# Will this change to a Trainium2 kernel pass its check?

The kernel runs 3 model parts in a row (wan, longf, mobilellm) on the 8 cores of one Trainium2 chip. It is written with Tile and Bass and kept as a source tree under src/, which a build step joins into one file. The check builds it, runs it in the instruction-level simulator with the race detector on, and compares the outputs with a reference. The source before the change passes.

## The change

~~~diff
--- a/src/common/arena.py
+++ b/src/common/arena.py
@@ -1,6 +1,6 @@
 from src.common.base import BF, F32, U8, nbytes
 ARENA_BYTES = 206 * 1024
-RING_SLOTS, SLOT_BYTES = 18, 6144
+RING_SLOTS, SLOT_BYTES = 20, 6144
 PAD = 64
 FAR = 5
 def round_up(n):
--- a/src/common/attend.py
+++ b/src/common/attend.py
@@ -14,12 +14,13 @@
 def columns_of(k):
     return k.shape[1] if len(k.shape) == 2 else k.shape[1] * k.shape[2]
 class Attend:
-    def __init__(self, kit, s, units, wide, out_bank, heat=(), refill=(None, None), banks=(0, 1, 2), step=None):
+    def __init__(self, kit, s, units, tag, out_bank, heat=(), refill=(None, None), banks=(0, 1, 2), step=None):
+        wide = tag == "wide"
         self.banks, self.step = banks, step or (lambda n, place: None)
         self.back = 2 if wide else len(banks)
         self.refill = refill
         self.kit, self.s, self.units, self.wide, self.out_bank, self.heat = kit, s, units, wide, out_bank, heat
-        self.probs, self.turns = (kit.sb[name + "_wide" * wide] for name in ("prob", "prob_t"))
+        self.probs, self.turns = kit.sb[f"prob_{tag}"], kit.sb[f"prob_t_{tag}"]
         self.scored, self.topped, self.exped, self.ready, self.turned, self.emptied, self.mixed = ({} for _ in range(7))
         self.freed = {}
     def score_banks(self, n):
--- a/src/common/exchange.py
+++ b/src/common/exchange.py
@@ -6,7 +6,7 @@
 STREAMS = 3
 SLOTS = 32
 @contextmanager
-def broadcast(kit, pairs, kind, pattern):
+def broadcast(kit, pairs, kind, pattern, block=False):
     kit.turn += 1
     outs = [dst for dst, _ in pairs]
     sems = SLOTS if kit.turn == 1 else len(pairs)
@@ -15,9 +15,9 @@
         words = [pattern] * len(pairs) if isinstance(pattern, str) else pattern
         incs = [cc.remote_dma_broadcast_einops(dst, src, remote_sem=sem, **{kind: word}) for (dst, src), sem, word in zip(pairs, cc.sems, words)]
         for dst, sem, inc in zip(outs, cc.sems, incs):
-            cc.wait_inc(sem, inc, acquire=[dst])
-def gather(kit, pairs, pattern):
-    return broadcast(kit, pairs, "repeat", pattern)
+            cc.wait_inc(sem, inc, acquire=[dst], block_collective=block)
+def gather(kit, pairs, pattern, block=False):
+    return broadcast(kit, pairs, "repeat", pattern, block)
 def scatter(kit, pairs, pattern):
     return broadcast(kit, pairs, "rearrange", pattern)
 @contextmanager
--- a/src/longf/attend.py
+++ b/src/longf/attend.py
@@ -31,7 +31,7 @@
             kit.nc.scalar.preload_act_table_set(EXP_SET)
             parts = Parts(kit, s)
             parts.begin()
-            pipe = Attend(kit, s, [unit(kit, parts, n) for n in range(len(UNITS))], False, lambda n: bank_of(UNITS[n][0]), banks=(0, 1), step=parts.step)
+            pipe = Attend(kit, s, [unit(kit, parts, n) for n in range(len(UNITS))], "l", lambda n: bank_of(UNITS[n][0]), banks=(0, 1), step=parts.step)
             pipe.run()
             parts.finish()
             pipe.finish(sb["l_q"], sb["l_k"], sb["l_v"], sb["upper"], sb["lower"])
--- a/src/longf/down.py
+++ b/src/longf/down.py
@@ -128,7 +128,7 @@
     d.turn()
     s.finish(s.dve, sb["y1x"], sb["l_yx"], sb["l_zs"], sb["l_zn"], sb["l_x1"], sb["l_x2"], sb["l_st"], sb["l_vecs"], sb["m_ys"], sb["ones_sq"])
     s.finish(s.act, sb["y1"], sb["l_zs"], sb["l_zn"], sb["l_x1"], sb["l_x2"], sb["l_st"], sb["l_vecs"], sb["eps5"], sb["eps6"], sb["l_hid"])
-    s.finish(pe, sb["l_hid"], sb["l_zs"], sb["m_ys"], sb["l_yx"], sb["ident"], sb["ones_sq"], sb["heat"], *kit.ps)
+    s.finish(pe, sb["l_hid"], sb["l_zs"], sb["m_ys"], sb["l_yx"], sb["ident"], sb["ones_sq"], *kit.ps)
 def rows_of(kit, whole, r):
     at = 128 + C.MAIN * r
     return [(whole[at:at + C.MAIN, :], kit.sb["y1"][:]), (whole[EXTRA * r:EXTRA * r + EXTRA, :], kit.sb["y1x"][:])]
--- a/src/longf/enter.py
+++ b/src/longf/enter.py
@@ -2,6 +2,7 @@
 from src.common.exchange import gather
 from src.common.lines import section
 from src.longf import config as C
+from src.wan import config as W, down
 def load(kit, s, engine):
     sb, ins, pid = kit.sb, kit.ins, kit.pid_sp
     rows, brow = sb["l_rows"], sb["l_brow"]
@@ -51,23 +52,35 @@
                 dve.did(nc.vector.tensor_tensor(out=total[0:1, 14:15], in0=total[0:1, 6:7], in1=sb["l_bsum"][:, 0, 0:1], op=ALU.subtract))
                 dve.after(dve)
         s.finish(dve, sb["l_ws"], sb["l_bsum"], total, ones)
-def hand_over(kit, ahead):
-    nc, sb = kit.nc, kit.sb
+def turn_own(kit, s, j, ready, line):
+    nc, sb, p = kit.nc, kit.sb, kit.bank16(6 + j)[:, 0:384]
+    s.pe.after(s.dve, ready)
+    for f in range(3):
+        last = nc.tensor.transpose(p[:, 128 * f:128 * f + 128], sb["y0_lo"][:, (3 * j + f) * 128:(3 * j + f + 1) * 128], sb["ident"][:])
+    line.after(s.pe, s.pe.did(last))
+    src, out = p.rearrange("p (f t s) -> p f t s", f=3, t=2), sb["l_xs"][:, 3 * j:3 * j + 3, :]
+    for lo, hi, at, n in ((0, C.MAIN, 0, 32), (C.MAIN, C.OWN, 32, 8)):
+        to, frm = out[:, :, lo:hi].rearrange("p f (t s) -> p f t s", t=2), src[:, :, :, at:at + n]
+        line.did(line.engine.activation(to, frm, ACT.Copy) if line is s.act else line.engine.tensor_copy(to, frm))
+    s.touch(line, 6 + j)
+    s.finish(line, sb["l_xs"])
+def hand_over(kit):
+    sb = kit.sb
     flat = lambda x, dims: x[:].rearrange(f"{dims} f u -> {dims} (f u)")
     with gather(kit, [(flat(sb["l_x"], "p r"), flat(sb["l_xs"], "p"))], "R p f -> S p R f"):
         with section(kit, "longf hand-over") as s:
-            y0 = sb["y0_lo"]
-            ahead(s)
-            for j in range(2):
-                p = kit.bank16(6 + j)[:, 0:384]
-                for f in range(3 * j, 3 * j + 3):
-                    last = nc.tensor.transpose(p[:, (f - 3 * j) * 128:(f - 3 * j + 1) * 128], y0[:, f * 128:(f + 1) * 128], sb["ident"][:])
-                line = s.act if j else s.dve
-                line.after(s.pe, s.pe.did(last))
-                src, out = p.rearrange("p (f t s) -> p f t s", f=3, t=2), sb["l_xs"][:, 3 * j:3 * j + 3, :]
-                for lo, hi, at, n in ((0, C.MAIN, 0, 32), (C.MAIN, C.OWN, 32, 8)):
-                    to, frm = out[:, :, lo:hi].rearrange("p f (t s) -> p f t s", t=2), src[:, :, :, at:at + n]
-                    line.did(line.engine.activation(to, frm, ACT.Copy) if line is s.act else line.engine.tensor_copy(to, frm))
-                s.finish(line, sb["l_xs"], kit.ps[3])
-            s.finish(s.pe, y0, sb["ident"])
+            own = down.Own(kit, s, 0)
+            own.part(0, 0, W.HT)
+            own.part(1, 0, 12)
+            own.add(0)
+            own.empty(0)
+            own.part(1, 12, W.HT)
+            own.add(1)
+            own.empty(1)
+            own.drop(hold=True)
+            turn_own(kit, s, 0, own.emptied[0], s.act)
+            down.ahead(kit, s)
+            turn_own(kit, s, 1, own.emptied[1], s.dve)
+            own.finish()
+            s.finish(s.pe, sb["y0_lo"])
 
--- a/src/longf/output.py
+++ b/src/longf/output.py
@@ -1,9 +1,10 @@
 from src.common.base import ACT, ALU, RSQRT_SET
 from src.common.norms import rsqrt_once
-from src.common.warm import warm
 from src.longf import config as C
 from src.longf.norm import add_up, affine, affine_block, divide, minus_mean, over, row
+from src.wan import config as W, down
 PIECES = ((0, 3), (3, 5), (5, 6))
+LATE = (4, 8)
 def piece(kit, p):
     lo, hi = PIECES[p]
     return kit.bank(p)[:, 0:C.OWN * (hi - lo)].rearrange("p (f u) -> p f u", u=C.OWN)
@@ -15,10 +16,11 @@
     views = [s.weights(f"l_o{i}") for i in range(2)]
     one, sums, ends = sb["ones_sq"][0:1, 0:C.OWN], kit.bank(3)[:, 0:C.OWN], []
     add_up(kit, sums, lambda j: sb["l_xs"][:, j, :], range(C.KT), last=None)
+    for j in range(C.KT):
+        mm(block(kit, j), lhsT=sb["ident"][:], rhs=sb["l_xs"][:, j, :], start=j in (lo for lo, _ in PIECES), stop=False, skip_group_check=True)
     for part in range(2):
         mm(sums, lhsT=sb["l_bsum"][:, part, :], rhs=one, start=False, stop=False)
     for j in range(C.KT):
-        mm(block(kit, j), lhsT=sb["ident"][:], rhs=sb["l_xs"][:, j, :], start=j in (lo for lo, _ in PIECES), stop=False, skip_group_check=True)
         mm(block(kit, j), lhsT=sb["l_brow"][:, 128 * j:128 * j + 128], rhs=one, start=False, stop=False, skip_group_check=True)
     for part in range(2):
         for k in range(C.GROUPS):
@@ -33,10 +35,14 @@
 def run(kit, s):
     nc, sb, pe, dve, act = kit.nc, kit.sb, s.pe, s.dve, s.act
     nc.scalar.preload_act_table_set(RSQRT_SET)
+    own = down.Own(kit, s, 1)
+    own.part(0, 0, W.HT)
+    own.add(0)
+    own.empty(0)
+    own.part(1, 0, LATE[0])
     summed, ends = matmuls(kit, s)
-    s.drop("l_o0", hold=True)
-    s.drop("l_o1", hold=True)
-    s.refill(upto="m_up3")
+    own.part(1, *LATE)
+    s.keep(*own.names)
     x, squares, total = sb["l_x1"], sb["l_zs"], kit.bank(4)[:, 0:C.OWN]
     dve.after(pe, summed)
     minus_mean(kit, s, kit.bank(3)[:, 0:C.OWN], C.D)
@@ -47,15 +53,20 @@
         pe.after(act, act.did(nc.scalar.activation(squares[:, 1, lo:hi, :], x[:, lo:hi, :], ACT.Square)))
         last = add_up(kit, total, lambda j: squares[:, 1, j, :], range(lo, hi))
     act.after(pe, pe.did(last))
-    warm(kit, s, 5, 6)
+    own.part(1, LATE[1], W.HT)
+    own.add(1)
+    own.drop(("l_qkv", "l_o0", "l_o1"), hold=True)
+    s.refill(upto="m_up3")
     dve.after(act, rsqrt_once(s, row(kit, "rstd"), total, "eps5", 1.0 / C.D))
     divided = divide(kit, s, x, 0)
     divide(kit, s, x, 1)
     ready = affine(kit, s, lambda j: sb[f"l_x1t{j // 3}"][:, j % 3, :], 44, divided)
+    own.empty(1)
+    own.finish()
     dve.did(nc.vector.tensor_tensor(out=x[:], in0=x[:], in1=over(row(kit, "rstd"), C.KT), op=ALU.mult))
     dve.after(dve)
     for j in range(C.KT):
         affine_block(kit, s, x[:, j, :], x[:, j, :], 44 + j, 69 + j)
     s.finish(pe, sb["l_mix_all"], sb["l_xs"], sb["l_ws"], sb["l_bsum"], sb["l_brow"])
-    return ready
+    return ready, {6 + c: (dve, own.emptied[c]) for c in range(2)}
 
--- a/src/longf/plan.py
+++ b/src/longf/plan.py
@@ -7,7 +7,7 @@
     ("l_ws", [128, 2, KT, 128], BF, "w_down", "l_down"), ("l_bsum", [1, 2, 128], BF, "w_down", "l_down"),
     ("l_xs", [128, KT, OWN], BF, "w_down", "l_down"), ("l_x", [128, 8, KT, OWN], BF, "w_down", "l_attn"), ("l_xt", [128, KT, T], BF, "l_qkv", "l_attn"),
     ("l_q", [128, T], BF, "l_qkv", "l_attn"), ("l_k", [128, T], BF, "l_qkv", "l_attn"), ("l_v", [128, TILES, 128], BF, "l_qkv", "l_attn"),
-    ("prob", [128, 3, 512], BF, "l_qkv", "m_attn"), ("prob_t", [128, 3, 512], BF, "l_qkv", "m_attn"), ("l_mix", [128, T], BF, "l_qkv", "l_o"), ("l_mix_all", [128, 8, OWN], BF, "l_qkv", "l_o"),
+    ("prob_l", [128, 3, 512], BF, "l_qkv", "l_attn"), ("prob_t_l", [128, 3, 512], BF, "l_qkv", "l_attn"), ("l_mix", [128, T], BF, "l_qkv", "l_o"), ("l_mix_all", [128, 8, OWN], BF, "l_qkv", "l_o"),
     ("l_x1", [128, KT, OWN], F32, "l_o", "l_down"), ("l_x2", [128, KT, OWN], F32, "l_o", "l_down"), ("l_st", [128, 4, OWN], F32, "l_o", "l_down"),
     ("l_zs", [128, 2, KT, OWN], BF, "l_o", "l_down"), ("l_zn", [128, KT, OWN], BF, "l_o", "l_down"),
     *((f"l_x1t{j}", [128, 3, OWN], BF, "l_o", "l_down") for j in range(2)), ("l_hid", [128, HT, OWN], BF, "l_o", "l_down"),
--- a/src/longf/up.py
+++ b/src/longf/up.py
@@ -1,6 +1,6 @@
 from src.common.base import ACT
 from src.longf import config as C
-def run(kit, s, ready):
+def run(kit, s, ready, taken):
     nc, sb, pe, act, done = kit.nc, kit.sb, s.pe, s.act, {}
     for m in range(C.HT):
         if m % 4 == 0:
@@ -8,6 +8,8 @@
         p = kit.bank(m % 8)[:, 0:C.OWN]
         if m >= 8:
             pe.after(act, done[m - 8])
+        elif m in taken:
+            pe.after(*taken[m])
         for f in range(C.KT):
             if m == 0 and f % 3 == 0:
                 pe.after(*ready[f // 3])
--- a/src/longf/weights.py
+++ b/src/longf/weights.py
@@ -11,6 +11,6 @@
     w = rows(ins["longf_w_o"][:, :])
     out += [block("l_o0", w[:, 0:4, :], (4, D)), block("l_o1", w[:, 4:6, :], (2, D))]
     out += [block(f"l_up{i}", rows(ins["longf_w_up"][:, 512 * i:512 * i + 512]), (KT, 512)) for i in range(6)]
-    out += [block(f"l_down{i}", rows(ins["longf_w_down"][512 * i:512 * i + 512, :]), (4, D)) for i in range(6)]
+    out += [block(f"l_down{i}", rows(ins["longf_w_down"][512 * i:512 * i + 512, :]), (4, D), True) for i in range(6)]
     return out
 
--- a/src/mobilellm/attend.py
+++ b/src/mobilellm/attend.py
@@ -43,7 +43,7 @@
         with section(kit, "mobilellm attention") as s:
             tiles = Tiles(kit, s)
             tiles.begin()
-            pipe = Attend(kit, s, [unit(kit, s, tiles, n) for n in range(len(UNITS))], False, lambda n: UNITS[n][1], [(2, 1)] * 2, banks=(0, 1), step=tiles.step)
+            pipe = Attend(kit, s, [unit(kit, s, tiles, n) for n in range(len(UNITS))], "m", lambda n: UNITS[n][1], [(2, 1)] * 2, banks=(0, 1), step=tiles.step)
             pipe.run()
             tiles.finish()
             pipe.finish(sb["m_qk"], sb["m_raw"], sb["lower"])
--- a/src/mobilellm/enter.py
+++ b/src/mobilellm/enter.py
@@ -14,7 +14,7 @@
     s.finish(s.dve, sb["m_cos"], sb["m_sin"], sb["m_cos2"], sb["m_sin2"])
 def spread(kit):
     flat = lambda x, dims: x[:].rearrange(f"{dims} f u -> {dims} (f u)")
-    return gather(kit, [(flat(kit.sb["m_yt"], "p r"), flat(kit.sb["m_ys"], "p")), (kit.sb["m_r_all"][:], kit.sb["m_rs"][:])], ("R p f -> S p R f", "R p f -> S (R p) f"))
+    return gather(kit, [(flat(kit.sb["m_yt"], "p r"), flat(kit.sb["m_ys"], "p")), (kit.sb["m_r_all"][:], kit.sb["m_rs"][:])], ("R p f -> S p R f", "R p f -> S (R p) f"), True)
 def fold_attention(kit, s):
     sb = kit.sb
     w = s.weights("m_qkv", s.dve)
--- a/src/mobilellm/plan.py
+++ b/src/mobilellm/plan.py
@@ -9,6 +9,7 @@
     ("m_rs", [1, OWN], F32, "l_o", "m_in"), ("m_r_all", [8, OWN], F32, "l_down", "m_attn"), ("m_rstd", [128, 4], F32, "m_qkv", "m_attn"),
     ("m_xt", [128, 6, T], BF, "m_qkv", "m_attn"), ("m_yo", [128, BLOCKS, 128], BF, "m_qkv", "m_o"),
     ("m_ra", [128, 2, 256], BF, "m_qkv", "m_attn"), ("m_rb", [128, 2, 256], BF, "m_qkv", "m_attn"), ("m_rot", [128, 4, 6, 64], BF, "m_qkv", "m_attn"),
+    ("prob_m", [128, 3, 512], BF, "m_qkv", "m_attn"), ("prob_t_m", [128, 3, 512], BF, "m_qkv", "m_attn"),
     ("m_qk", [128, 4, 3, 128], BF, "m_qkv", "m_attn"),
     ("m_raw", [128, 4, 320], BF, "m_qkv", "m_attn"),
     ("m_mix_a", [128, 4, 128], BF, "m_qkv", "m_o"), ("m_mix_b", [64, 4, 128], BF, "m_qkv", "m_o"),
--- a/src/schedule.py
+++ b/src/schedule.py
@@ -65,43 +65,39 @@
         m_enter.load(kit, s, nc.sync)
     up.run(kit)
     down.send(kit, 0)
+    l_enter.vectors(kit)
     l_enter.row_sums(kit)
-    down.keep_own(kit, 0)
-    l_enter.vectors(kit)
-    l_enter.hand_over(kit, lambda s: down.ahead(kit, s))
+    l_enter.hand_over(kit)
     down.send(kit, 1)
-    return collect_half(kit, 0)
-def longf_layer(kit, y0_lo):
+    y0_lo, half = whole_half(kit, 0)
+    with collect(kit, [y0_lo[:, :]], lambda r: [(0, rows_of(y0_lo, half, r))]):
+        pass
+    return y0_lo
+def longf_layer(kit):
     l_attend.run(kit)
-    down.keep_own(kit, 1, ("l_qkv",))
-    y0_hi = collect_half(kit, 1)
     with m_enter.spread(kit):
         with section(kit, "longf rows") as s:
-            ready = l_output.run(kit, s)
+            ready, taken = l_output.run(kit, s)
             m_enter.tables(kit, s)
-            hidden = l_up.run(kit, s, ready)
+            hidden = l_up.run(kit, s, ready, taken)
             m_enter.fold_attention(kit, s)
             l_down.run(kit, s, hidden)
-    store_whole(kit, 0, y0_lo, 0)
-    return y0_hi
-def mobilellm_layer(kit, y0_hi):
-    nc, sb = kit.nc, kit.sb
-    y1 = nc.dram_tensor("y1_whole", list(kit.outs[1].shape), BF)
-    with collect(kit, [y1[:, :]], lambda r: [(0, l_down.rows_of(kit, y1, r))]):
+def mobilellm_layer(kit, y0_lo):
+    y0_hi, half = whole_half(kit, 1)
+    y1 = kit.nc.dram_tensor("y1_whole", list(kit.outs[1].shape), BF)
+    with collect(kit, [y1[:, :], y0_hi[:, :]], lambda r: [(0, l_down.rows_of(kit, y1, r)), (1, rows_of(y0_hi, half, r))]):
         pass
     m_attend.run(kit)
+    store_whole(kit, 0, y0_lo, 0)
     store_whole(kit, 0, y0_hi, y0_hi.shape[1])
     m_output.run(kit)
     m_up.run(kit)
     store_whole(kit, 1, y1, parts=2)
     m_down.run(kit)
     on_rank0(kit, lambda engine: m_down.store(engine, kit))
-def collect_half(kit, half):
+def whole_half(kit, half):
     own = kit.sb["y0_hi" if half else "y0_lo"]
-    whole = kit.nc.dram_tensor(f"y0_whole{half}", [kit.outs[0].shape[0], own.shape[1]], BF)
-    with collect(kit, [whole[:, :]], lambda r: [(0, rows_of(whole, own, r))]):
-        pass
-    return whole
+    return kit.nc.dram_tensor(f"y0_whole{half}", [kit.outs[0].shape[0], own.shape[1]], BF), own
 def store_whole(kit, i, whole, first=0, parts=1):
     n = whole.shape[0] // parts
     def body(engine):
@@ -120,6 +116,6 @@
         kit.stream = Stream(kit, join_loads(w_weights.loads(kit), l_weights.loads(kit), m_weights.loads(kit)))
         with tc.manual_schedule(engines={POOL, SP}):
             y0_lo = wan_layer(kit)
-            y0_hi = longf_layer(kit, y0_lo)
-            mobilellm_layer(kit, y0_hi)
+            longf_layer(kit)
+            mobilellm_layer(kit, y0_lo)
 
--- a/src/wan/attention.py
+++ b/src/wan/attention.py
@@ -36,7 +36,7 @@
     with scatter(kit, [(sb[f"mix_all{h}"][:], sb[f"mix{h}"][:]) for h in range(C.HEADS)], "R p S j -> S p R j"):
         with section(kit, "wan attention") as s:
             gates = Gates(kit, s)
-            pipe = Attend(kit, s, [unit(kit, s, n) for n in range(C.HEADS * C.TILES)], True, lambda n: 6 + n % 2, HEAT, REFILL, step=gates.step)
+            pipe = Attend(kit, s, [unit(kit, s, n) for n in range(C.HEADS * C.TILES)], "wide", lambda n: 6 + n % 2, HEAT, REFILL, step=gates.step)
             gates.pipe = pipe
             pipe.run()
             s.finish(s.dve, sb["vecs"])
--- a/src/wan/down.py
+++ b/src/wan/down.py
@@ -3,7 +3,7 @@
 from src.common.lines import section
 from src.wan import config as C
 from src.wan.up import block
-AHEAD = 10
+AHEAD = 4
 def matmuls(kit, s, half, t, banks, views, steps=None):
     for c, lo, hi in steps or ((0, 0, C.HT), (1, 0, C.HT)):
         for m in range(lo, hi):
@@ -12,9 +12,8 @@
             last = kit.nc.tensor.matmul(banks[c], lhsT=kit.sb["hid"][rows, m, 128 * t:128 * t + 128], rhs=w, start=m == 0, stop=t == 1 and m == C.HT - 1)
         s.pe.did(last)
 def ahead(kit, s):
-    views = [s.weights(f"w_down1_{i}") for i in range(3)]
-    matmuls(kit, s, 1, 1, [kit.bank(4)[:, 0:384]], views, ((0, 0, AHEAD),))
-    s.keep(*(f"w_down1_{i}" for i in range(3)))
+    matmuls(kit, s, 1, 1, [kit.bank(4)[:, 0:384]], [s.weights("w_down1_0")], ((0, 0, AHEAD),))
+    s.keep("w_down1_0")
     s.finish(s.pe, kit.sb["hid"], kit.ps[2])
 def send(kit, half):
     nc, sb = kit.nc, kit.sb
@@ -31,23 +30,33 @@
                 s.finish(line, sb[f"part{half}"], kit.ps[2 * half])
             s.finish(s.pe, sb["hid"])
             s.keep(*(f"w_down{half}_{i}" for i in range(5)))
-def keep_own(kit, half, also=()):
-    nc, sb = kit.nc, kit.sb
-    y0 = sb["y0_hi" if half else "y0_lo"]
-    with section(kit, f"wan down {half} own") as s:
-        pe, dve = s.pe, s.dve
-        views = [s.weights(f"w_down{half}_{i}") for i in range(5)]
-        banks = [kit.bank(4 * half + 2 + c)[:, 0:384] for c in range(2)]
-        matmuls(kit, s, half, 0, banks, views)
-        for name in (*(f"w_down{half}_{i}" for i in range(5)), *also):
-            s.drop(name, hold=half == 0)
-        for c in range(2):
-            cut = slice(half * C.HALF + c * 384, half * C.HALF + (c + 1) * 384)
-            n = pe.did(nc.tensor.matmul(banks[c], lhsT=sb["ident"][:], rhs=sb[f"part{half}_oth"][:, c * 384:(c + 1) * 384], start=False, stop=True))
-            dve.after(pe, n)
-            dve.did(nc.vector.tensor_tensor(out=sb["x2g"][:, c * 384:(c + 1) * 384], in0=banks[c], in1=sb["gate5"][:, cut], op=ALU.mult))
-            dve.after(dve)
-            dve.did(nc.vector.tensor_tensor(out=y0[:, c * 384:(c + 1) * 384], in0=sb["x2g"][:, c * 384:(c + 1) * 384], in1=sb["x2"][:, cut], op=ALU.add))
-        s.finish(dve, sb["x2g"], y0, sb["x2"], sb["gate5"], kit.ps[2 * half + 1])
-        s.finish(pe, sb["hid"], sb["ident"], sb[f"part{half}_oth"])
+class Own:
+    def __init__(self, kit, s, half):
+        self.kit, self.s, self.half = kit, s, half
+        self.names = [f"w_down{half}_{i}" for i in range(5)]
+        self.views = [s.weights(name) for name in self.names]
+        self.banks = [kit.bank(4 * half + 2 + c)[:, 0:384] for c in range(2)]
+        self.y0, self.added, self.emptied = kit.sb["y0_hi" if half else "y0_lo"], {}, {}
+    def part(self, c, lo, hi):
+        matmuls(self.kit, self.s, self.half, 0, self.banks, self.views, ((c, lo, hi),))
+    def add(self, c):
+        other = self.kit.sb[f"part{self.half}_oth"][:, c * 384:(c + 1) * 384]
+        self.added[c] = self.s.pe.did(self.kit.nc.tensor.matmul(self.banks[c], lhsT=self.kit.sb["ident"][:], rhs=other, start=False, stop=True))
+    def empty(self, c):
+        nc, sb, dve = self.kit.nc, self.kit.sb, self.s.dve
+        cut = slice(self.half * C.HALF + c * 384, self.half * C.HALF + (c + 1) * 384)
+        dve.after(self.s.pe, self.added[c])
+        if c:
+            dve.after(dve, self.emptied[0])
+        dve.did(nc.vector.tensor_tensor(out=sb["x2g"][:], in0=self.banks[c], in1=sb["gate5"][:, cut], op=ALU.mult))
+        self.s.touch(dve, 4 * self.half + 2 + c)
+        dve.after(dve)
+        self.emptied[c] = dve.did(nc.vector.tensor_tensor(out=self.y0[:, c * 384:(c + 1) * 384], in0=sb["x2g"][:], in1=sb["x2"][:, cut], op=ALU.add))
+    def drop(self, also=(), hold=False):
+        for name in (*self.names, *also):
+            self.s.drop(name, hold=hold)
+    def finish(self):
+        sb = self.kit.sb
+        self.s.finish(self.s.dve, sb["x2g"], self.y0, sb["x2"], sb["gate5"])
+        self.s.finish(self.s.pe, sb["hid"], sb["ident"], sb[f"part{self.half}_oth"])
 
--- a/src/wan/plan.py
+++ b/src/wan/plan.py
@@ -11,9 +11,9 @@
     ("mem", [128, D], BF, "w_mod", "w_qkv"), ("mem_t", [128, KT, 128], BF, "w_qkv", "w_qkv"),
     ("mk", [128, G], BF, "w_qkv", "w_qkv"), ("memkv", [128, 6, 128], BF, "w_qkv", "w_o"),
     ("memkv_all", [128, 8, 6, 128], BF, "w_qkv", "w_cross"),
-    ("brow", [128, D], BF, "w_qkv", "l_o"), ("brow_g", [128, 768], BF, "w_mod", "w_qkv"),
+    ("brow", [128, D], BF, "w_attn", "w_cq"), ("brow_g", [128, 768], BF, "w_mod", "w_qkv"),
     ("g_q", [128, G], BF, "w_mod", "w_qkv"), ("g_k", [128, G], BF, "w_mod", "w_qkv"), ("g_ck", [128, G], BF, "w_mod", "w_qkv"),
-    ("g_cq", [128, D], BF, "w_qkv", "w_cq"),
+    ("g_cq", [128, D], BF, "w_attn", "w_cq"),
     *((f"x_half{j}", [128, 2, D], BF, "w_mod", "w_ln") for j in range(2)), ("ln_stat", [128, 84], F32, "w_ln", "w_ln"), *((f"h_t{b}", [128, KT, 256], BF, "w_ln", "w_qkv") for b in range(2)),
     ("cos", [128, TILES, 64], BF, "w_mod", "w_ln"), ("sin", [128, TILES, 64], BF, "w_mod", "w_ln"),
     ("cos2", [128, TILES, 64, 2], BF, "w_ln", "w_qkv"), ("sin2", [128, TILES, 64, 2], BF, "w_ln", "w_qkv"),
@@ -28,13 +28,13 @@
     ("prob_wide", [128, 3, 1024], BF, "w_attn", "w_attn"), ("prob_t_wide", [128, 3, 1024], BF, "w_attn", "w_attn"),
     ("diag", [128, 3, 2, 128], BF, "w_attn", "m_attn"), ("att_stat", [128, 24], F32, "w_attn", "m_attn"),
     *((f"mix{h}", [128, 8, 64], BF, "w_attn", "w_mix") for h in range(3)), *((f"mix_all{h}", [128, 8, 64], BF, "w_attn", "w_o") for h in range(3)),
-    ("x_own", [128, D], BF, "w_qkv", "w_o"), ("gate2", [128, D], BF, "w_attn", "w_o"), ("gate5", [128, D], BF, "w_attn", "l_o"),
+    ("x_own", [128, D], BF, "w_attn", "w_o"), ("gate2", [128, D], BF, "w_attn", "w_o"), ("gate5", [128, D], BF, "w_attn", "l_o"),
     ("x1", [128, D], F32, "w_o", "w_up"), ("b_co", [128, D], BF, "w_attn", "w_o"), ("b_down", [128, D], BF, "w_up", "w_up"), ("x1_b", [128, D], BF, "w_o", "w_o"), *((f"x1_t{c}", [128, 4, 128], BF, "w_o", "w_cq") for c in range(3)),
     ("q2", [128, D], BF, "w_cq", "w_cq"), *((f"q2_t{c}", [128, 4, 128], BF, "w_cq", "w_cross") for c in range(3)), ("cq", [128, 4], F32, "w_cq", "w_cross"),
     ("p2", [128, H, 256], BF, "w_cross", "w_cross"), ("p2_t", [128, 2 * H, 128], BF, "w_cross", "w_cross"),
     *((f"cmix{c}", [128, 4, 128], BF, "w_cross", "w_co") for c in range(3)), ("x2", [128, D], F32, "w_co", "l_o"),
     ("x2_h", [128, D], BF, "w_co", "w_co"), *((f"h2{o}{c}", [128, 4, 128], BF, "w_co", "w_up") for c in range(3) for o in ("", "_oth")),
-    ("hid", [128, HT, 256], BF, "w_up", "l_o"), ("x2g", [128, HALF], F32, "w_down", "l_o"),
+    ("hid", [128, HT, 256], BF, "w_up", "l_o"), ("x2g", [128, 384], F32, "w_down", "l_o"),
     *((f"part{i}{o}", [128, HALF], BF, "w_down", "l_o") for i in range(2) for o in ("", "_oth")),
     *((f"y0_{h}", [128, HALF], BF, "w_down", "l_up") for h in ("lo", "hi")),
 ]
~~~

## Review

Nothing has been printed yet apart from the change itself, which alters the ring slots in src/common/arena.py and tile lifetimes in the plans. How does src/common/arena.py place tiles, ring slots and stages, and where is the limit checked?

~~~text
$ cat -n src/common/arena.py | sed -n '1,80p'
1	from src.common.base import BF, F32, U8, nbytes
2	ARENA_BYTES = 206 * 1024
3	RING_SLOTS, SLOT_BYTES = 18, 6144
4	PAD = 64
5	FAR = 5
6	def round_up(n):
7	    return (n + PAD - 1) // PAD * PAD
8	def plan(rows, stages, base):
9	    for far in range(FAR, 0, -1):
10	        out = place(rows, stages, base, far)
11	        if not isinstance(out, str):
12	            return out
13	    raise AssertionError(out)
14	def place(rows, stages, base, far):
15	    at = {s: i for i, s in enumerate(stages)}
16	    size_of = lambda r: round_up(nbytes(r[1], r[2]))
17	    life = lambda r: at[r[4]] - at[r[3]] + 1
18	    todo = sorted(rows, key=lambda r: (life(r) < len(stages), -life(r) * size_of(r), r[0]))
19	    placed, out = [], {}
20	    for name, shape, dtype, first, last in todo:
21	        lo, hi, size = at[first], at[last], round_up(nbytes(shape, dtype))
22	        assert lo <= hi and name not in out, name
23	        best = None
24	        for offset in sorted({0, *(o + s for o, s, _, _ in placed), *(o - size for o, _, _, _ in placed)}):
25	            if offset < 0 or offset + size > base:
26	                continue
27	            gap = far
28	            for o, s, a, b in placed:
29	                if o < offset + size and offset < o + s:
30	                    gap = min(gap, a - hi if a > hi else lo - b)
31	            if gap > 0 and (best is None or gap > best[0]):
32	                best = (gap, offset)
33	        if not best:
34	            return f"{name}: no {size} bytes at {first}..{last}"
35	        placed.append((best[1], size, lo, hi))
36	        out[name] = (best[1], shape, dtype)
37	    return out
38	class Arena:
39	    def __init__(self, ctx, nc, rows, groups, stages):
40	        region = ctx.enter_context(nc.sbuf_tensor("arena", [128, ARENA_BYTES], U8))
41	        base = nc.lookup_mloc(region).addr
42	        self.ring = [
43	            nc.alloc_sbuf_tensor_at(f"ring{i}", [128, SLOT_BYTES // 2], BF, offset=base + i * SLOT_BYTES)
44	            for i in range(RING_SLOTS)
45	        ]
46	        at, self.of, named = RING_SLOTS * SLOT_BYTES, {}, {r[0]: r for r in rows}
47	        for group in groups:
48	            size = 0
49	            for name in group:
50	                _, shape, dtype, _, _ = named.pop(name)
51	                self.of[name] = nc.alloc_sbuf_tensor_at(name, list(shape), dtype, offset=base + at)
52	                size = max(size, round_up(nbytes(shape, dtype)))
53	            at += size
54	        for name, (offset, shape, dtype) in plan(list(named.values()), stages, ARENA_BYTES - at).items():
55	            self.of[name] = nc.alloc_sbuf_tensor_at(name, list(shape), dtype, offset=base + at + offset)
56	        self.ps = [ctx.enter_context(nc.psum_tensor(f"ps{i}", [128, 1024], F32)) for i in range(4)]
57	    def __getitem__(self, name):
58	        return self.of[name]
~~~

The arena places the tiles outside the groups by lifetime, inside 206 KiB less the ring and the groups, and fails with an assertion if no gap is left; tiles placed so may share bytes when their stages are disjoint. Which stages, groups and rows does src/schedule.py hand over, and in what order do the layers run?

~~~text
$ cat -n src/schedule.py | sed -n '1,80p'
1	from contextlib import ExitStack
2	from src import landing
3	from src.common import consts
4	from src.common.arena import Arena
5	from src.common.base import BF, POOL, SP, Kit
6	from src.common.exchange import collect, on_rank0
7	from src.common.lines import section
8	from src.common.stream import Stream
9	from src.longf import attend as l_attend, down as l_down, enter as l_enter, output as l_output, plan as l_plan, up as l_up
10	from src.longf import weights as l_weights
11	from src.mobilellm import attend as m_attend, down as m_down, enter as m_enter, output as m_output, plan as m_plan
12	from src.mobilellm import up as m_up, weights as m_weights
13	from src.wan import attention as w_attention, bias as w_bias, cross, cross_output, down, memkv, mod, norm, output, plan as w_plan, qkv, up
14	from src.wan import weights as w_weights
15	from src.wan.tokens import own, rows_of
16	FIRST, LAST = w_plan.STAGES[0], m_plan.STAGES[-1]
17	GROUPS_OF_LOADS = ("load_a", "load_c0", "load_x0", "load_x1", "load_b", "load_c", "load_d", "load_e", "load_f", "load_h", "load_i", "load_j", "load_k")
18	def join_loads(first, second, third):
19	    at = [load.name for load in second].index("l_down0")
20	    return first + second[:at] + third[:1] + second[at:] + third[1:]
21	def begin(kit):
22	    sync = kit.nc.sync
23	    with section(kit, "loads") as s:
24	        mod.load(kit, s)
25	        norm.load(kit, s, 0, sync, kit.pid_sp)
26	        s.prefetch(2)
27	        norm.load(kit, s, 1, sync, kit.pid_sp)
28	        consts.load_halves(kit, s, kit.nc.scalar)
29	        s.prefetch(2)
30	        w_bias.load(kit, s)
31	        w_bias.load_gains(kit, s)
32	        norm.load_rope(kit, s, sync, kit.pid_sp)
33	        s.load("load_b", kit.sb["mem"], [(kit.sb["mem"][:], kit.ins["wan_mem"][:, :])])
34	        consts.load_pick(kit, s, sync, kit.pid_sp)
35	def late_loads(kit):
36	    with section(kit, "late loads") as s:
37	        w_bias.load_late(kit, s, kit.nc.sync)
38	        s.load("load_e", kit.sb["x_own"], own(kit.sb["x_own"], kit.ins["wan_x"], kit.pid_sp))
39	def wan_layer(kit):
40	    nc = kit.nc
41	    consts.build(kit)
42	    begin(kit)
43	    norm.measure(kit)
44	    norm.run(kit)
45	    norm.rope_tables(kit)
46	    qkv.queries(kit)
47	    qkv.keys(kit)
48	    mod.second(kit)
49	    qkv.values(kit)
50	    qkv.turned_keys(kit)
51	    qkv.turned_queries(kit)
52	    late_loads(kit)
53	    w_attention.run(kit)
54	    with memkv.share(kit):
55	        pass
56	    mod.spread(kit)
57	    with section(kit, "cross gain") as s:
58	        w_bias.load_gain(kit, s)
59	    output.run(kit)
60	    cross.run(kit)
61	    cross_output.run(kit)
62	    with section(kit, "longf loads") as s:
63	        w_bias.load_down(kit, s)
64	        l_enter.load(kit, s, nc.sync)
65	        m_enter.load(kit, s, nc.sync)
66	    up.run(kit)
67	    down.send(kit, 0)
68	    l_enter.row_sums(kit)
69	    down.keep_own(kit, 0)
70	    l_enter.vectors(kit)
71	    l_enter.hand_over(kit, lambda s: down.ahead(kit, s))
72	    down.send(kit, 1)
73	    return collect_half(kit, 0)
74	def longf_layer(kit, y0_lo):
75	    l_attend.run(kit)
76	    down.keep_own(kit, 1, ("l_qkv",))
77	    y0_hi = collect_half(kit, 1)
78	    with m_enter.spread(kit):
79	        with section(kit, "longf rows") as s:
80	            ready = l_output.run(kit, s)
~~~

src/schedule.py line 52 places the late loads after the turned queries and before attention. How do the sections, lines, finish, touch, keep, drop and hold work in src/common/lines.py?

~~~text
$ cat -n src/common/lines.py | sed -n '1,78p'
1	from contextlib import contextmanager
2	class Line:
3	    def __init__(self, engine, sem):
4	        self.engine, self.sem, self.n = engine, sem, 0
5	    def did(self, inst, by=1):
6	        inst.then_inc(self.sem, by)
7	        self.n += by
8	        return self.n
9	    def after(self, line, n=None):
10	        self.engine.wait_ge(line.sem, line.n if n is None else n)
11	class Section:
12	    def __init__(self, kit):
13	        nc, sem = kit.nc, kit.sems
14	        self.kit, self.done, self.loaded, self.read, self.groups, self.touched = kit, {}, {}, {}, {}, {}
15	        self.pe, self.dve, self.act = Line(nc.tensor, sem["pe"]), Line(nc.vector, sem["dve"]), Line(nc.scalar, sem["act"])
16	        self.pool, self.sp = Line(nc.gpsimd, sem["pool"]), Line(nc.sync, sem["sp"])
17	    def finish(self, line, *tensors, n=None):
18	        self.done.setdefault((line.sem, line.n if n is None else n), []).extend(t[:] for t in tensors)
19	    def touch(self, line, *banks):
20	        for bank in banks:
21	            self.touched[line.sem, bank // 2] = line.n
22	    def load(self, group, tensor, parts, engine=None, reads=()):
23	        engine = engine or self.kit.nc.sync
24	        sem = self.kit.sems[group]
25	        entry = self.groups.setdefault(group, [sem, 0, []])
26	        for dst, src in parts:
27	            engine.dma_start(out=dst, in_=src).then_inc(sem, 16)
28	            entry[1] += 16
29	        entry[2] += [tensor, *reads]
30	    def weights(self, name, line=None):
31	        stream = self.kit.stream
32	        slot = stream.slot(name)
33	        if slot in self.loaded:
34	            (line or self.pe).engine.wait_ge(stream.sems[slot], self.loaded[slot])
35	        return stream.get(name)
36	    def drop(self, name, line=None, n=None, hold=False):
37	        stream, line = self.kit.stream, line or self.pe
38	        self.read[stream.slot(name)] = (line, line.n if n is None else n)
39	        stream.release(name)
40	        if not hold:
41	            self.refill()
42	    def refill(self, line=None, n=None, upto=None):
43	        stream = self.kit.stream
44	        if line:
45	            self.sp.after(line, n)
46	        while (slot := stream.free(upto)) is not None:
47	            if slot in self.read:
48	                self.sp.after(*self.read[slot])
49	            self.loaded[slot] = stream.issue(self.loaded.get(slot, 0))
50	    def prefetch(self, count):
51	        stream = self.kit.stream
52	        for _ in range(count):
53	            slot = stream.free(None)
54	            self.loaded[slot] = stream.issue()
55	    def keep(self, *names, line=None):
56	        stream, line = self.kit.stream, line or self.pe
57	        for name in names:
58	            self.read[stream.slot(name)] = (line, line.n)
59	    def close(self):
60	        stream = self.kit.stream
61	        for slot, (line, n) in self.read.items():
62	            if slot not in self.loaded:
63	                self.finish(line, stream.slots[slot], n=n)
64	        for (sem, pair), n in self.touched.items():
65	            self.done.setdefault((sem, n), []).append(self.kit.ps[pair][:])
66	        for line in (self.pe, self.dve, self.act, self.pool, self.sp):
67	            if line.n:
68	                self.done.setdefault((line.sem, line.n), [])
69	        for sem, n, tensors in self.groups.values():
70	            self.done.setdefault((sem, n), []).extend(t[:] for t in tensors)
71	        for slot, n in self.loaded.items():
72	            self.done.setdefault((stream.sems[slot], n), []).append(stream.slots[slot][:])
73	@contextmanager
74	def section(kit, name):
75	    s = Section(kit)
76	    with kit.tc.tile_critical(name=name, done=s.done):
77	        yield s
78	        s.close()
~~~

A section collects its releases in a done table, drop records a reader count per slot, and hold postpones only the refill; keep records a reader without releasing the slot. How does src/common/stream.py allot slots, and which order do refills follow?

~~~text
$ cat -n src/common/stream.py | sed -n '1,55p'
1	from src.common.arena import RING_SLOTS, SLOT_BYTES
2	class Load:
3	    def __init__(self, name, shape, parts, whole=False):
4	        size = 2
5	        for d in shape:
6	            size *= d
7	        assert size <= SLOT_BYTES, (name, size)
8	        self.name, self.shape, self.parts, self.whole = name, shape, parts, whole
9	PIECE = 512
10	WHOLE = 1537
11	def pieces(dst, src):
12	    n = dst.shape[-1]
13	    parts = -(-n // PIECE)
14	    if parts == 1 or n % parts or n >= WHOLE:
15	        return [(dst, src)]
16	    size = n // parts
17	    at = (slice(None),) * (len(dst.shape) - 1)
18	    return [(dst[(*at, slice(i * size, (i + 1) * size))], src[(*at, slice(i * size, (i + 1) * size))]) for i in range(parts)]
19	def block(name, src, shape, whole=False):
20	    return Load(name, shape, lambda view: [(view, src)], whole)
21	class Stream:
22	    def __init__(self, kit, loads):
23	        self.nc, self.slots, self.loads = kit.nc, kit.sb.ring, loads
24	        self.at = {load.name: i for i, load in enumerate(loads)}
25	        assert len(self.at) == len(loads)
26	        self.issued, self.released = 0, 0
27	        self.sems = [kit.tc.alloc_semaphore(f"slot{i}") for i in range(RING_SLOTS)]
28	    def view(self, i):
29	        load = self.loads[i]
30	        n = 1
31	        for d in load.shape:
32	            n *= d
33	        flat = self.slots[i % RING_SLOTS][:, 0:n]
34	        dims = " ".join(f"d{j}" for j in range(len(load.shape)))
35	        return flat.rearrange(f"p ({dims}) -> p {dims}", **{f"d{j}": d for j, d in enumerate(load.shape)})
36	    def issue(self, count=0):
37	        i = self.issued
38	        load = self.loads[i]
39	        for dst, src in (piece for pair in load.parts(self.view(i)) for piece in ([pair] if load.whole else pieces(*pair))):
40	            self.nc.sync.dma_start(out=dst, in_=src).then_inc(self.sems[i % RING_SLOTS], 16)
41	            count += 16
42	        self.issued += 1
43	        return count
44	    def slot(self, name):
45	        return self.at[name] % RING_SLOTS
46	    def free(self, upto):
47	        ready = self.issued < min(self.at[upto] if upto else len(self.loads), self.released + RING_SLOTS)
48	        return self.issued % RING_SLOTS if ready else None
49	    def release(self, name):
50	        assert self.at[name] == self.released, (name, self.loads[self.released].name)
51	        self.released += 1
52	    def get(self, name):
53	        i = self.at[name]
54	        assert self.released <= i < self.issued, (name, i, self.released, self.issued)
55	        return self.view(i)
~~~

Slots are the load index modulo RING_SLOTS, release must follow the order of loads, and get asserts that the load is issued and not released. Which index has each wan load, and how large are the loads?

~~~text
$ cat -n src/wan/weights.py | sed -n '1,27p'
1	from src.common.base import ds
2	from src.common.stream import Load, block
3	from src.wan.config import D, G, HALF, UP_BLOCKS
4	def loads(kit):
5	    ins, out = kit.ins, []
6	    rows = lambda src, k, n: src[k * 128:(k + n) * 128].rearrange("(k p) c -> p k c", p=128)
7	    def grouped(name):
8	        w = ins[f"wan_w_{name}"]
9	        return [block(f"w_{name}{i}", rows(w, 6 * i, 6), (6, G)) for i in range(2)]
10	    w_a, w_b = (ins["wan_w_mod"][:, ds(kit.pid_sp % 2 * n + at, n)] for at, n in ((0, D), (3072, 2 * D)))
11	    first = [block(f"w_mod_a{k // 2}", rows(w_a, k, n), (n, D)) for k, n in ((0, 2), (2, 1))]
12	    rest = [block(f"w_mod_b{k}", rows(w_b, k, 1), (1, 2 * D)) for k in range(3)]
13	    out += first + grouped("q") + grouped("k") + grouped("ck") + rest + grouped("v") + grouped("cv")
14	    w_o = ins["wan_w_o"][:, :].rearrange("(g h p) c -> p g h c", h=3, p=128)
15	    out += [block(f"w_o{i}", w_o[:, i % 2 * 2:i % 2 * 2 + 2, i // 2, :], (2, D)) for i in range(6)]
16	    for name in ("cq", "co"):
17	        out += [block(f"w_{name}{i}", rows(ins[f"wan_w_{name}"], 2 * i, 2), (2, D), True) for i in range(6)]
18	    for b, (c, n) in enumerate(UP_BLOCKS):
19	        out += [block(f"w_up{b}_{i}", rows(ins["wan_w_up"], 6 * i, 6)[:, :, c:c + n], (6, n)) for i in range(2)]
20	    w = ins["wan_w_down"]
21	    for half in range(2):
22	        cols = slice(half * HALF, (half + 1) * HALF)
23	        out += [block(f"w_down{half}_{i}", rows(w, 4 * i, 4)[:, :, cols], (4, HALF), True) for i in range(4)]
24	        last = lambda view, cols=cols: [(view[:, 0, :], w[2048:2176, cols]), (view[64:128, 1, :], w[2176:2240, cols])]
25	        out.append(Load(f"w_down{half}_4", (2, HALF), last))
26	    assert all(isinstance(x, Load) for x in out)
27	    return out
~~~

The wan order is mod_a, q, k, ck, mod_b, v, cv, o, cq, co, up and then w_down0 and w_down1 with five each. Which lines of src/ drop, keep, prefetch, refill or take a weight, so that the issue and release counts of the ring can be followed?

~~~text
$ grep -rnE '\.(drop|keep|prefetch|refill|weights|touch)\(|refill' src
src/wan/down.py:15:    views = [s.weights(f"w_down1_{i}") for i in range(3)]
src/wan/down.py:17:    s.keep(*(f"w_down1_{i}" for i in range(3)))
src/wan/down.py:23:            views = [s.weights(f"w_down{half}_{i}") for i in range(5)]
src/wan/down.py:33:            s.keep(*(f"w_down{half}_{i}" for i in range(5)))
src/wan/down.py:39:        views = [s.weights(f"w_down{half}_{i}") for i in range(5)]
src/wan/down.py:43:            s.drop(name, hold=half == 0)
src/wan/norm.py:78:        s.refill(dve, ready, "w_cq1")
src/wan/cross.py:24:        self.s.touch(dve, (4, 6, 0)[g])
src/wan/cross.py:36:        self.s.touch(act, (4, 6, 0)[g])
src/wan/cross.py:63:        self.s.touch(act, 2)
src/wan/cross.py:65:        self.s.touch(dve, 2)
src/wan/cross.py:79:        self.s.touch(dve, (4, 6, 5)[g])
src/wan/output.py:12:        s.refill(pe, ends[0])
src/wan/mod.py:14:    views = [s.weights(n) for n in names]
src/wan/mod.py:21:        s.drop(n, hold=True)
src/wan/wide.py:7:            views[j // 2] = s.weights(f"w_{name}{j // 2}")
src/wan/wide.py:19:            s.drop(f"w_{name}{j // 2}", hold=hold)
src/wan/wide.py:26:        s.drop(f"w_{name}{i}", hold=hold)
src/wan/up.py:17:                views[b] = [s.weights(f"w_up{b}_{i}") for i in range(2)]
src/wan/up.py:43:                s.refill(pe, n)
src/wan/up.py:49:                    s.drop(f"w_up{m // 4}_{i}", hold=m > 11)
src/wan/memkv.py:8:        w = s.weights(f"w_{name}{i}")
src/wan/memkv.py:12:        s.drop(f"w_{name}{i}", hold=True)
src/wan/qkv.py:9:    w = [s.weights(f"w_{name}{j}") for j in range(2)] if i == 0 else [kit.stream.get(f"w_{name}{j}") for j in range(2)]
src/wan/qkv.py:17:        s.drop(f"w_{name}0", hold=True)
src/wan/qkv.py:18:        s.drop(f"w_{name}1", hold=True)
src/wan/qkv.py:20:            s.refill(upto="w_cq1")
src/mobilellm/down.py:6:    views, ends = [s.weights(f"{name}{i}") for i in range(3)], []
src/mobilellm/down.py:26:            s.drop(f"m_keep{i}")
src/mobilellm/down.py:45:                s.drop(f"m_send{i}")
src/mobilellm/output.py:14:            views = [s.weights(f"m_o{a}") for a in range(3)]
src/mobilellm/output.py:33:                s.drop(f"m_o{i}", hold=True)
src/mobilellm/output.py:46:            s.keep(*(f"m_up{k}" for k in OWN))
src/mobilellm/project.py:26:        self.s.touch(dve, 3)
src/mobilellm/project.py:31:        self.s.touch(act, SUMS[i])
src/mobilellm/project.py:60:        self.s.touch(act, 7)
src/mobilellm/project.py:74:        self.s.refill(upto="m_send0")
src/mobilellm/enter.py:20:    w = s.weights("m_qkv", s.dve)
src/mobilellm/enter.py:29:    s.drop("m_qkv", s.dve, hold=True)
src/mobilellm/up.py:23:        s.refill(*ready[C.BLOCKS])
(77 lines in all)
~~~

Drop sites are listed, with 37 lines cut off. src/schedule.py now sends y0_hi only after the longf down stage. How long do y0_hi and its neighbours live in src/wan/plan.py?

~~~text
$ cat -n src/wan/plan.py | sed -n '1,40p'
1	from src.common.base import BF, F32
2	from src.wan.config import D, G, H, HALF, HEADS, HT, KT, TILES
3	STAGES = ["w_mod", "w_ln", "w_qkv", "w_attn", "w_mix", "w_o", "w_cq", "w_cross", "w_co", "w_up", "w_down", "w_out"]
4	BUFFERS = [
5	    ("cond_row", [1, 384], BF, "w_mod", "w_mod"), ("cond", [128, 3], BF, "w_mod", "w_attn"),
6	    ("vec_rows", [93, 128], BF, "w_mod", "w_mod"), ("vecs", [128, 93], F32, "w_mod", "w_up"),
7	    ("mod_a", [128, 12], F32, "w_mod", "w_mod"), ("mod_a_row", [12, 1, 128], F32, "w_mod", "w_ln"), ("mod_a_rows", [96, 1, 128], F32, "w_mod", "w_ln"),
8	    ("mod_b", [128, 24], F32, "w_qkv", "w_qkv"), ("mod_b_row", [12, 2, 128], F32, "w_qkv", "w_attn"), ("mod_b_rows", [96, 2, 128], F32, "w_qkv", "w_attn"),
9	    ("gate_rows", [12, 2, 128], BF, "w_qkv", "w_attn"),
10	    ("mod", [128, 72], F32, "w_mod", "w_co"),
11	    ("mem", [128, D], BF, "w_mod", "w_qkv"), ("mem_t", [128, KT, 128], BF, "w_qkv", "w_qkv"),
12	    ("mk", [128, G], BF, "w_qkv", "w_qkv"), ("memkv", [128, 6, 128], BF, "w_qkv", "w_o"),
13	    ("memkv_all", [128, 8, 6, 128], BF, "w_qkv", "w_cross"),
14	    ("brow", [128, D], BF, "w_qkv", "l_o"), ("brow_g", [128, 768], BF, "w_mod", "w_qkv"),
15	    ("g_q", [128, G], BF, "w_mod", "w_qkv"), ("g_k", [128, G], BF, "w_mod", "w_qkv"), ("g_ck", [128, G], BF, "w_mod", "w_qkv"),
16	    ("g_cq", [128, D], BF, "w_qkv", "w_cq"),
17	    *((f"x_half{j}", [128, 2, D], BF, "w_mod", "w_ln") for j in range(2)), ("ln_stat", [128, 84], F32, "w_ln", "w_ln"), *((f"h_t{b}", [128, KT, 256], BF, "w_ln", "w_qkv") for b in range(2)),
18	    ("cos", [128, TILES, 64], BF, "w_mod", "w_ln"), ("sin", [128, TILES, 64], BF, "w_mod", "w_ln"),
19	    ("cos2", [128, TILES, 64, 2], BF, "w_ln", "w_qkv"), ("sin2", [128, TILES, 64, 2], BF, "w_ln", "w_qkv"),
20	    ("raw", [128, 2, G], BF, "w_qkv", "w_qkv"), ("rope_a", [128, 2, G], BF, "w_qkv", "w_qkv"), ("rope_b", [128, 2, G], BF, "w_qkv", "w_qkv"),
21	    ("rot", [128, 2, TILES, G], BF, "w_qkv", "w_qkv"), ("square", [128, 512], BF, "w_qkv", "w_cq"),
22	    ("ssq", [128, 9], F32, "w_qkv", "w_qkv"), ("sum_row", [9, 128], F32, "w_qkv", "w_qkv"), ("sum_rows", [72, 128], F32, "w_qkv", "w_qkv"),
23	    ("rstd", [128, 9], F32, "w_qkv", "w_qkv"), ("stat", [128, 64], F32, "w_cross", "w_co"),
24	    ("diag8", [128, 8, 128], BF, "w_qkv", "w_qkv"), ("diag4", [128, 4, 128], BF, "w_cross", "w_cross"), ("diag_m", [128, 128], BF, "w_qkv", "w_qkv"),
25	    *((f"k_{o}{h}", [128, 512], BF, "w_qkv", "w_attn") for h in range(HEADS) for o in ("own", "oth")),
26	    ("v_own", [128, TILES, G], BF, "w_qkv", "w_attn"), ("v_oth", [128, TILES, G], BF, "w_qkv", "w_attn"),
27	    *((f"q_t{h}", [128, 512], BF, "w_qkv", "w_attn") for h in range(HEADS)),
28	    ("prob_wide", [128, 3, 1024], BF, "w_attn", "w_attn"), ("prob_t_wide", [128, 3, 1024], BF, "w_attn", "w_attn"),
29	    ("diag", [128, 3, 2, 128], BF, "w_attn", "m_attn"), ("att_stat", [128, 24], F32, "w_attn", "m_attn"),
30	    *((f"mix{h}", [128, 8, 64], BF, "w_attn", "w_mix") for h in range(3)), *((f"mix_all{h}", [128, 8, 64], BF, "w_attn", "w_o") for h in range(3)),
31	    ("x_own", [128, D], BF, "w_qkv", "w_o"), ("gate2", [128, D], BF, "w_attn", "w_o"), ("gate5", [128, D], BF, "w_attn", "l_o"),
32	    ("x1", [128, D], F32, "w_o", "w_up"), ("b_co", [128, D], BF, "w_attn", "w_o"), ("b_down", [128, D], BF, "w_up", "w_up"), ("x1_b", [128, D], BF, "w_o", "w_o"), *((f"x1_t{c}", [128, 4, 128], BF, "w_o", "w_cq") for c in range(3)),
33	    ("q2", [128, D], BF, "w_cq", "w_cq"), *((f"q2_t{c}", [128, 4, 128], BF, "w_cq", "w_cross") for c in range(3)), ("cq", [128, 4], F32, "w_cq", "w_cross"),
34	    ("p2", [128, H, 256], BF, "w_cross", "w_cross"), ("p2_t", [128, 2 * H, 128], BF, "w_cross", "w_cross"),
35	    *((f"cmix{c}", [128, 4, 128], BF, "w_cross", "w_co") for c in range(3)), ("x2", [128, D], F32, "w_co", "l_o"),
36	    ("x2_h", [128, D], BF, "w_co", "w_co"), *((f"h2{o}{c}", [128, 4, 128], BF, "w_co", "w_up") for c in range(3) for o in ("", "_oth")),
37	    ("hid", [128, HT, 256], BF, "w_up", "l_o"), ("x2g", [128, HALF], F32, "w_down", "l_o"),
38	    *((f"part{i}{o}", [128, HALF], BF, "w_down", "l_o") for i in range(2) for o in ("", "_oth")),
39	    *((f"y0_{h}", [128, HALF], BF, "w_down", "l_up") for h in ("lo", "hi")),
40	]
~~~

Which longf tiles start at l_down or later, and could therefore share the bytes of y0_hi, whose lifetime the change leaves at l_up?

~~~text
$ cat -n src/longf/plan.py | sed -n '1,15p'
1	from src.common.base import BF, F32
2	from src.longf.config import D, HT, KT, MAIN, OWN, T, TILES
3	STAGES = ["l_in", "l_qkv", "l_attn", "l_o", "l_up", "l_down", "l_out"]
4	BUFFERS = [
5	    ("l_rows", [75, 128], BF, "w_up", "w_down"), ("l_vecs", [128, 75], F32, "w_up", "m_up"), ("l_bq", [128, 1], F32, "w_up", "l_attn"),
6	    ("l_brow", [1, D], BF, "w_up", "l_down"), ("l_junk", [128, D], BF, "w_down", "w_down"), ("l_wsum", [128, 16], F32, "w_down", "w_down"),
7	    ("l_ws", [128, 2, KT, 128], BF, "w_down", "l_down"), ("l_bsum", [1, 2, 128], BF, "w_down", "l_down"),
8	    ("l_xs", [128, KT, OWN], BF, "w_down", "l_down"), ("l_x", [128, 8, KT, OWN], BF, "w_down", "l_attn"), ("l_xt", [128, KT, T], BF, "l_qkv", "l_attn"),
9	    ("l_q", [128, T], BF, "l_qkv", "l_attn"), ("l_k", [128, T], BF, "l_qkv", "l_attn"), ("l_v", [128, TILES, 128], BF, "l_qkv", "l_attn"),
10	    ("prob", [128, 3, 512], BF, "l_qkv", "m_attn"), ("prob_t", [128, 3, 512], BF, "l_qkv", "m_attn"), ("l_mix", [128, T], BF, "l_qkv", "l_o"), ("l_mix_all", [128, 8, OWN], BF, "l_qkv", "l_o"),
11	    ("l_x1", [128, KT, OWN], F32, "l_o", "l_down"), ("l_x2", [128, KT, OWN], F32, "l_o", "l_down"), ("l_st", [128, 4, OWN], F32, "l_o", "l_down"),
12	    ("l_zs", [128, 2, KT, OWN], BF, "l_o", "l_down"), ("l_zn", [128, KT, OWN], BF, "l_o", "l_down"),
13	    *((f"l_x1t{j}", [128, 3, OWN], BF, "l_o", "l_down") for j in range(2)), ("l_hid", [128, HT, OWN], BF, "l_o", "l_down"),
14	    ("l_yx", [128, KT, OWN - MAIN], BF, "l_o", "l_down"), ("y1", [MAIN, D], BF, "l_o", "m_up"), ("y1x", [OWN - MAIN, D], BF, "l_o", "m_up"),
15	]
~~~

Which mobilellm tiles begin at l_down or m_in, and what is the order of stages at the end of the kernel?

~~~text
$ cat -n src/mobilellm/plan.py | sed -n '1,23p'
1	from src.common.base import BF, F32
2	from src.mobilellm.config import BLOCKS, OWN, T, WIDE
3	STAGES = ["m_in", "m_qkv", "m_attn", "m_o", "m_up", "m_down", "m_out"]
4	BUFFERS = [
5	    ("m_wqkv", [128, 6, 320], BF, "l_o", "m_attn"),
6	    ("m_cos", [128, 4, 32], BF, "w_up", "l_down"), ("m_sin", [128, 4, 32], BF, "w_up", "l_down"),
7	    ("m_cos2", [128, 4, 64], BF, "l_o", "m_attn"), ("m_sin2", [128, 4, 64], BF, "l_o", "m_attn"),
8	    ("m_ys", [128, 6, OWN], BF, "l_o", "m_in"), ("m_yt", [128, 8, 6, OWN], BF, "l_down", "m_attn"),
9	    ("m_rs", [1, OWN], F32, "l_o", "m_in"), ("m_r_all", [8, OWN], F32, "l_down", "m_attn"), ("m_rstd", [128, 4], F32, "m_qkv", "m_attn"),
10	    ("m_xt", [128, 6, T], BF, "m_qkv", "m_attn"), ("m_yo", [128, BLOCKS, 128], BF, "m_qkv", "m_o"),
11	    ("m_ra", [128, 2, 256], BF, "m_qkv", "m_attn"), ("m_rb", [128, 2, 256], BF, "m_qkv", "m_attn"), ("m_rot", [128, 4, 6, 64], BF, "m_qkv", "m_attn"),
12	    ("m_qk", [128, 4, 3, 128], BF, "m_qkv", "m_attn"),
13	    ("m_raw", [128, 4, 320], BF, "m_qkv", "m_attn"),
14	    ("m_mix_a", [128, 4, 128], BF, "m_qkv", "m_o"), ("m_mix_b", [64, 4, 128], BF, "m_qkv", "m_o"),
15	    ("m_mix_a_all", [128, 6, 128], BF, "m_qkv", "m_o"), ("m_mix_b_all", [128, 3, 128], BF, "m_qkv", "m_o"),
16	    ("m_x1", [128, BLOCKS, 128], F32, "m_o", "m_down"), ("m_xo", [128, BLOCKS, 128], BF, "m_o", "m_up"), ("m_xr", [128, 4, 128], BF, "m_o", "m_up"),
17	    ("m_xg", [128, BLOCKS, 128], BF, "m_o", "m_up"), ("m_sq", [128, BLOCKS, 128], BF, "m_o", "m_up"),
18	    ("m_xrg", [128, 4, 128], BF, "m_up", "m_up"), ("m_sqr", [128, 4, 128], BF, "m_up", "m_up"), ("m_norm", [128, 128], F32, "m_up", "m_up"),
19	    ("m_gate", [128, 2, 512], F32, "m_up", "m_up"), ("m_up", [128, 2, 512], F32, "m_up", "m_up"), ("m_sg", [128, 2, 512], BF, "m_up", "m_up"),
20	    *((f"m_hid{b}", [128, 4, 128], BF, "m_up", "m_out") for b in range(3)), ("m_part", [128, WIDE], BF, "m_down", "m_out"), ("m_part_oth", [128, WIDE], BF, "m_down", "m_out"),
21	    ("y2_0", [128, 384], BF, "m_out", "m_out"), ("y2_1", [128, 256], BF, "m_out", "m_out"),
22	    ("y2_all", [128, 4, 1152], BF, "m_down", "m_out"),
23	]
~~~

The three plans show y0_hi ending at l_up while m_yt and m_r_all start at l_down, so the stages alone would not rule out sharing there, and a late read of y0_hi would then be exposed. The plan has 26 stages in the order wan, longf, mobilellm, and src/landing.py holds groups of tiles that share one address. Which tiles land together there, and are y0_hi, m_yt and y1 among them?

~~~text
$ cat -n src/landing.py | sed -n '1,7p'
1	GROUPS = (
2	    ("memkv_all", "l_x", "m_yt", "y2_all"),
3	    ("k_oth0", "l_mix_all"), ("k_oth1",), ("k_oth2",),
4	    ("v_oth", "m_mix_a_all"),
5	    ("mod_a_rows",), ("sum_rows",), ("mod_b_rows", "m_r_all"),
6	    ("mix_all0", "h2_oth0", "part0_oth", "m_mix_b_all"), ("mix_all1", "h2_oth1", "part1_oth", "m_xr"), ("mix_all2", "h2_oth2", "m_part_oth"),
7	)
~~~

Landing groups hold m_yt with memkv_all, l_x and y2_all, and m_r_all with mod_b_rows, so neither can lie on y0_hi. In the ring, a slot that one section both loads and reads, but does not reload, loses its reader in src/common/lines.py lines 61 to 63. Does src/longf/up.py refill after it drops its six weights, and with which limit?

~~~text
$ cat -n src/longf/up.py | sed -n '1,21p'
1	from src.common.base import ACT
2	from src.longf import config as C
3	def run(kit, s, ready):
4	    nc, sb, pe, act, done = kit.nc, kit.sb, s.pe, s.act, {}
5	    for m in range(C.HT):
6	        if m % 4 == 0:
7	            w = s.weights(f"l_up{m // 4}")
8	        p = kit.bank(m % 8)[:, 0:C.OWN]
9	        if m >= 8:
10	            pe.after(act, done[m - 8])
11	        for f in range(C.KT):
12	            if m == 0 and f % 3 == 0:
13	                pe.after(*ready[f // 3])
14	            last = nc.tensor.matmul(p, lhsT=w[:, f, m % 4 * 128:m % 4 * 128 + 128], rhs=sb[f"l_x1t{f // 3}"][:, f % 3, :], start=f == 0, stop=f == C.KT - 1)
15	        act.after(pe, pe.did(last))
16	        done[m] = act.did(nc.scalar.activation(sb["l_hid"][:, m, :], p, ACT.Gelu_apprx_tanh, bias=sb["l_vecs"][:, 2 + m:3 + m]))
17	        if m % 4 == 3:
18	            s.drop(f"l_up{m // 4}", hold=True)
19	            s.refill(upto="m_up3")
20	    s.finish(pe, sb["l_x1t0"], sb["l_x1t1"])
21	    return done
~~~

src/longf/up.py gives its limit, m_up3. What precedes the refill in line 74 of src/mobilellm/project.py, and what does the queue that issues it wait for first?

~~~text
$ cat -n src/mobilellm/project.py | sed -n '40,99p'
40	            sin = sb["m_sin2"][:, i, to].unsqueeze(1).to_broadcast([128, 4, 32])
41	            dve.did(nc.vector.tensor_tensor(out=b[:, :, to], in0=x[:, :, frm], in1=sin, op=ALU.mult))
42	    def add(self, i):
43	        nc, sb, dve = self.kit.nc, self.kit.sb, self.s.dve
44	        a, b = (sb[name][:, i % 2, :].rearrange("p (h e) -> p h e", h=4) for name in ("m_ra", "m_rb"))
45	        rot, twice = sb["m_rot"][:, i, :, :], lambda v: v[:, 3:4, :].to_broadcast([128, 2, 64])
46	        dve.after(dve)
47	        dve.did(nc.vector.tensor_tensor(out=rot[:, 0:2, :], in0=a[:, 0:2, :], in1=b[:, 0:2, :], op=ALU.add))
48	        dve.did(nc.vector.tensor_tensor(out=rot[:, 2:4, :], in0=twice(a), in1=twice(b), op=ALU.add))
49	        self.added[i] = dve.did(nc.vector.tensor_tensor(out=rot[:, 4:6, :], in0=a[:, 2:4, :], in1=b[:, 2:4, :], op=ALU.add))
50	    def turn(self, i):
51	        kit, pe, act = self.kit, self.s.pe, self.s.act
52	        pe.after(self.s.dve, self.added[i])
53	        if i:
54	            pe.after(act, self.stored[i - 1])
55	        p, flat = kit.bank16(7)[:, 0:384], kit.sb["m_rot"][:, i, :, :].rearrange("p h e -> p (h e)")
56	        for j in range(3):
57	            last = kit.nc.tensor.transpose(p[:, 128 * j:128 * j + 128], flat[:, 128 * j:128 * j + 128], kit.sb["ident"][:])
58	        act.after(pe, pe.did(last))
59	        self.stored[i] = act.did(kit.nc.scalar.activation(kit.sb["m_qk"][:, i, :, :], p.rearrange("p (a b) -> p a b", a=3), ACT.Copy))
60	        self.s.touch(act, 7)
61	    def residual(self):
62	        s, sb, pid = self.s, self.kit.sb, self.kit.pid_sp
63	        half = pid % 2
64	        for i in (1, 3):
65	            s.sp.after(*self.copied[i])
66	        parts = [(sb["m_yo"][:, lo:hi, :], sb["m_xt"][:, ds(at, hi - lo), ds(pid // 2 * 128, 128)]) for lo, hi, at in ((0, 2, half * 4), (2, 5, half * -2 + 2))]
67	        s.load("load_j", sb["m_yo"], parts, reads=[sb["m_xt"]])
68	    def begin(self):
69	        self.kit.nc.scalar.preload_act_table_set(EXP_SET)
70	        warm(self.kit, self.s, 5, 17)
71	        for i in range(4):
72	            self.copy(i)
73	        self.residual()
74	        self.s.refill(upto="m_send0")
75	        self.sums(0)
76	        self.columns()
77	        self.sums(1)
78	        self.sums(2)
79	        for i in range(3):
80	            self.empty(i)
81	        self.rotate(0)
82	        self.add(0)
83	        self.turn(0)
84	        self.sums(3)
85	        self.rotate(1)
86	        self.add(1)
87	        self.turn(1)
88	        self.empty(3)
89	    def step(self, n, place):
90	        if n < 2 and place == "middle":
91	            self.rotate(2 + n)
92	            self.add(2 + n)
93	        if n in (1, 2) and place == "last":
94	            self.turn(1 + n)
95	    def finish(self):
96	        s, sb = self.s, self.kit.sb
97	        s.finish(s.dve, sb["m_rstd"], sb["m_ra"], sb["m_rb"], sb["m_rot"], sb["m_cos2"], sb["m_sin2"], sb["m_yt"], sb["m_xt"], sb["m_raw"])
98	        s.finish(s.act, sb["m_raw"], sb["m_yt"], sb["m_xt"], sb["m_rstd"], sb["m_qk"])
99	        s.finish(s.pe, sb["m_r_all"], sb["ident_f"], sb["m_xt"], sb["m_wqkv"], sb["m_rot"])
~~~

Line 74 of src/mobilellm/project.py refills after residual waits for the copies. Landing groups take 25088 bytes, which leaves 62976 for the planned tiles. The question left is how the run comes out.

## Verdict

1. The change gives the ring 20 slots, splits keep_own into Own, and sends y0_hi with y1.
2. Memory: 210944 - 20*6144 = 88064; less 25088 for src/landing.py leaves 62976. Working the l_o tiles through the placement with far=1 fits, so the risk of too little memory is likely closed.
3. y0_hi is read after its last planned stage, l_up. Its possible intruders at l_down, m_yt and m_r_all, are in landing groups; tiles from m_qkv on come after the send.
4. Ring: 59 loads are issued when src/wan/up.py ends. For a slot that one section both loads and reads, src/common/lines.py lines 61 to 63 record no reader. The later refill, src/mobilellm/project.py line 74, follows line 65, where SP waits for copies of the gathered rows, likely behind the reads of the longf section. This risk weighs most and likely holds.
5. Banks 6 and 7: l_up now waits on taken, which is Own.emptied; x2g waits on emptied[0].
6. Open: the engines of the copies were not read; weighed as likely sound.

Forecast: passes.

## The check

~~~text
tile_stack_wan_longf_mobilellm.py: 49 modules, 2529 lines
Relative error of output 0 in the simulator: 2.555e-03
Relative error of output 1 in the simulator: 5.157e-03
Relative error of output 2 in the simulator: 6.198e-03
1 passed
~~~

## What the pass rests on

The run passed with relative errors of 2.555e-03, 5.157e-03 and 6.198e-03, which does not show why. The wait on taken in the changed longf up stage stands before the first matmuls of that stage into banks 6 and 7, which Own empties. Which engines run affine and divide, and could ready already order these reads?

~~~text
$ cat -n src/longf/norm.py | sed -n '1,28p'
1	from src.common.base import ACT, ALU
2	from src.longf.config import KT, OWN
3	ROWS = ("mean", "rstd", "square", "var")
4	def row(kit, name):
5	    return kit.sb["l_st"][:, ROWS.index(name), :]
6	def over(x, n):
7	    return x.unsqueeze(1).to_broadcast([128, n, OWN])
8	def minus_mean(kit, s, sums, count):
9	    return s.dve.did(kit.nc.vector.tensor_scalar(out=row(kit, "mean"), in0=sums, scalar1=-1.0 / count, scalar2=None, op0=ALU.mult))
10	def add_up(kit, psum, x, blocks, first=0, last=KT - 1):
11	    for j in blocks:
12	        inst = kit.nc.tensor.matmul(psum, lhsT=kit.sb["ones_sq"][:], rhs=x(j), start=j == first, stop=j == last)
13	    return inst
14	def divide(kit, s, c, h):
15	    cut = slice(3 * h, 3 * h + 3)
16	    return s.dve.did(kit.nc.vector.tensor_tensor(out=kit.sb["l_zn"][:, cut, :], in0=c[:, cut, :], in1=over(row(kit, "rstd"), 3), op=ALU.mult))
17	def affine(kit, s, out, first, divided, slots=slice(0, OWN)):
18	    nc, vecs, zn = kit.nc, kit.sb["l_vecs"], kit.sb["l_zn"]
19	    s.act.after(s.dve, divided)
20	    for j in range(3):
21	        s.act.did(nc.scalar.activation(out(j), zn[:, j, slots], ACT.Identity, scale=vecs[:, first + j:first + j + 1], bias=vecs[:, first + 6 + j:first + 7 + j]))
22	    s.dve.after(s.dve)
23	    for j in range(3, KT):
24	        affine_block(kit, s, out(j), zn[:, j, slots], first + j, first + 6 + j)
25	    return (s.act, s.act.n), (s.dve, s.dve.n)
26	def affine_block(kit, s, out, x, gain, shift):
27	    vecs = kit.sb["l_vecs"]
28	    return s.dve.did(kit.nc.vector.tensor_scalar(out=out, in0=x, scalar1=vecs[:, gain:gain + 1], scalar2=vecs[:, shift:shift + 1], op0=ALU.mult, op1=ALU.add))
~~~

The helpers in src/longf/norm.py are opened beside this. How do the lines of the changed src/longf/up.py stand, and what comes between the wait on ready at m equal to 0 and the write of bank 7?

~~~text
$ cat -n src/longf/up.py | sed -n '1,23p'
1	from src.common.base import ACT
2	from src.longf import config as C
3	def run(kit, s, ready, taken):
4	    nc, sb, pe, act, done = kit.nc, kit.sb, s.pe, s.act, {}
5	    for m in range(C.HT):
6	        if m % 4 == 0:
7	            w = s.weights(f"l_up{m // 4}")
8	        p = kit.bank(m % 8)[:, 0:C.OWN]
9	        if m >= 8:
10	            pe.after(act, done[m - 8])
11	        elif m in taken:
12	            pe.after(*taken[m])
13	        for f in range(C.KT):
14	            if m == 0 and f % 3 == 0:
15	                pe.after(*ready[f // 3])
16	            last = nc.tensor.matmul(p, lhsT=w[:, f, m % 4 * 128:m % 4 * 128 + 128], rhs=sb[f"l_x1t{f // 3}"][:, f % 3, :], start=f == 0, stop=f == C.KT - 1)
17	        act.after(pe, pe.did(last))
18	        done[m] = act.did(nc.scalar.activation(sb["l_hid"][:, m, :], p, ACT.Gelu_apprx_tanh, bias=sb["l_vecs"][:, 2 + m:3 + m]))
19	        if m % 4 == 3:
20	            s.drop(f"l_up{m // 4}", hold=True)
21	            s.refill(upto="m_up3")
22	    s.finish(pe, sb["l_x1t0"], sb["l_x1t1"])
23	    return done
~~~

The changed src/longf/up.py is opened beside this. In what order do the vector engine and the tensor engine pass affine, empty(1) and the return of taken in the changed src/longf/output.py?

~~~text
$ cat -n src/longf/output.py | sed -n '34,72p'
34	    return summed, ends
35	def run(kit, s):
36	    nc, sb, pe, dve, act = kit.nc, kit.sb, s.pe, s.dve, s.act
37	    nc.scalar.preload_act_table_set(RSQRT_SET)
38	    own = down.Own(kit, s, 1)
39	    own.part(0, 0, W.HT)
40	    own.add(0)
41	    own.empty(0)
42	    own.part(1, 0, LATE[0])
43	    summed, ends = matmuls(kit, s)
44	    own.part(1, *LATE)
45	    s.keep(*own.names)
46	    x, squares, total = sb["l_x1"], sb["l_zs"], kit.bank(4)[:, 0:C.OWN]
47	    dve.after(pe, summed)
48	    minus_mean(kit, s, kit.bank(3)[:, 0:C.OWN], C.D)
49	    dve.after(dve)
50	    for p, (lo, hi) in enumerate(PIECES):
51	        dve.after(pe, ends[p])
52	        act.after(dve, dve.did(nc.vector.tensor_tensor(out=x[:, lo:hi, :], in0=piece(kit, p), in1=over(row(kit, "mean"), hi - lo), op=ALU.add)))
53	        pe.after(act, act.did(nc.scalar.activation(squares[:, 1, lo:hi, :], x[:, lo:hi, :], ACT.Square)))
54	        last = add_up(kit, total, lambda j: squares[:, 1, j, :], range(lo, hi))
55	    act.after(pe, pe.did(last))
56	    own.part(1, LATE[1], W.HT)
57	    own.add(1)
58	    own.drop(("l_qkv", "l_o0", "l_o1"), hold=True)
59	    s.refill(upto="m_up3")
60	    dve.after(act, rsqrt_once(s, row(kit, "rstd"), total, "eps5", 1.0 / C.D))
61	    divided = divide(kit, s, x, 0)
62	    divide(kit, s, x, 1)
63	    ready = affine(kit, s, lambda j: sb[f"l_x1t{j // 3}"][:, j % 3, :], 44, divided)
64	    own.empty(1)
65	    own.finish()
66	    dve.did(nc.vector.tensor_tensor(out=x[:], in0=x[:], in1=over(row(kit, "rstd"), C.KT), op=ALU.mult))
67	    dve.after(dve)
68	    for j in range(C.KT):
69	        affine_block(kit, s, x[:, j, :], x[:, j, :], 44 + j, 69 + j)
70	    s.finish(pe, sb["l_mix_all"], sb["l_xs"], sb["l_ws"], sb["l_bsum"], sb["l_brow"])
71	    return ready, {6 + c: (dve, own.emptied[c]) for c in range(2)}
~~~

In src/longf/norm.py affine returns the counts that ready carries, and src/longf/output.py line 64 reads bank 7 in empty(1) after line 63 took them, so ready does not cover that read. With lines 11 and 12 of src/longf/up.py removed, what does the check report for bank 7?

Lines 11 and 12 of src/longf/up.py make the tensor engine wait for Own.emptied before it writes banks 6 and 7. Bank 6 is emptied at line 41 of src/longf/output.py, before the counts in ready. Bank 7 is emptied at line 64, after ready was taken at line 63. Without the wait nothing that was read orders the vector engine's read of bank 7 before the matmul of m equal to 7 that starts over it. The race detector should report a write of bank 7 on the tensor engine against that read.

~~~diff
--- a/src/longf/up.py
+++ b/src/longf/up.py
@@ -8,8 +8,6 @@
         p = kit.bank(m % 8)[:, 0:C.OWN]
         if m >= 8:
             pe.after(act, done[m - 8])
-        elif m in taken:
-            pe.after(*taken[m])
         for f in range(C.KT):
             if m == 0 and f % 3 == 0:
                 pe.after(*ready[f // 3])
~~~

Data race: the build passes, then the simulator likely stops with RaceCondition on PSUM bank 7, the second bank of ps3, between the matmul in line 14 of the patched src/longf/up.py and the tensor_tensor of Own.empty in src/wan/down.py.

~~~text
tile_stack_wan_longf_mobilellm.py: 49 modules, 2527 lines
E   concourse.bass_interp.WorkerRaceCondition: Worker process crashed during simulation: 1 (exit code 1), 2 (exit code 1), 3 (exit code 1), 4 (exit code 1), 5 (exit code 1), 6 (exit code 1), 7 (exit code 1), 8 (exit code 1)
E   Worker 1 raised bass_rust.PsumBankConflict: PSUM bank conflict (core 0): PE WRITE(ps3) and the earlier DVE READ(ps3) both use PSUM bank 7, partitions 0-31, and nothing orders them: the earlier instruction is DVE instruction #312 and engine PE is only synchronized with DVE instructions through #311. Two engines may not access one 2048-byte PSUM bank within the same 32-partition quadrant at the same time, reads included and whether or not their bytes overlap (here partitions 0-127 on DVE and 0-127 on PE): the bank is one single-ported RAM per partition and the hardware does not arbitrate. On trn2 the NEFF runs to completion and NRT reports TRAINIUM_NC_ERROR_TYPE_PSUM_COLLISION (NRT_EXEC_COMPLETED_WITH_ERR, code 1004), a colliding read can return corrupted data and a colliding Activation or DVE write is mostly dropped; measured for every pairing of a PE write, an Activation read or write and a DVE read or write in one block, clean across quadrants and across banks. Order the two with a semaphore wait, or put them on different banks. (neuron-cc's scheduler fences such pairs, in a pas
E   Prior Instruction I-4955 : DVE TensorTensor wait:S[dve]>=300 out=[dt.float32@timed_kernel/x2g_175_set:[[384, 128], [1, 384]]] in=[dt.float32@ps3_set+512:[[1024, 128], [1, 384]], dt.bfloat16@timed_kernel/gate5_151_set+1152:[[1536, 128], [1, 384]]] op=AluOpType.mult  update:S[dve]++1 layer=timed_kernel
E   Current Instruction I-5028 :  PE Matmult out=[dt.float32@ps3_set+512:[[1024, 128], [1, 80]]] in=[dt.bfloat16@timed_kernel/l_x1t0_263_set:[[240, 128], [1, 80]], dt.bfloat16@timed_kernel/ring17_111_set+384:[[3072, 128], [1, 128]]] start_tensor_calc=True stop_tensor_calc=False tile_size=(128, 128) tile_position=(0, 0)  layer=timed_kernel
E   Prior READ AP: PhysicalAccessPattern(ap=[[1024, 128], [1, 384]], offset=512, dtype=dt.float32, dynamic_ap_info=None, memref='ps3', memsetref='ps3_set', shape_register=None, bass_ap=None)
E   Current WRITE AP: PhysicalAccessPattern(ap=[[1024, 128], [1, 80]], offset=512, dtype=dt.float32, dynamic_ap_info=None, memref='ps3', memsetref='ps3_set', shape_register=None, bass_ap=None)
E   Prior Instruction Traceback:
E     File "test_sim_stack_wan_longf_mobilellm.py", line 1161, in test_tile_stack_wan_longf_mobilellm
E       _rtest()
E     File "test_sim_stack_wan_longf_mobilellm.py", line 867, in test_tile_stack_wan_longf_mobilellm
E       _ret = tile_stack_wan_longf_mobilellm_kernel(tc, ins, outs)
E     File "src/main.py:7, in tile_stack_wan_longf_mobilellm_kernel
E       schedule__run(tc, ins, outs)
E     File "src/schedule.py:119, in schedule__run
E       schedule__longf_layer(kit)
E     File "src/schedule.py:80, in schedule__longf_layer
E       ready, taken = longf_output__run(kit, s)
E     File "src/longf/output.py:64, in longf_output__run
E       own.empty(1)
E     File "src/wan/down.py:51, in empty
E       dve.did(nc.vector.tensor_tensor(out=sb["x2g"][:], in0=self.banks[c], in1=sb["gate5"][:, cut], op=common_base__ALU.mult))
E   Current Instruction Traceback:
E     File "test_sim_stack_wan_longf_mobilellm.py", line 1161, in test_tile_stack_wan_longf_mobilellm
E       _rtest()
E     File "test_sim_stack_wan_longf_mobilellm.py", line 867, in test_tile_stack_wan_longf_mobilellm
E       _ret = tile_stack_wan_longf_mobilellm_kernel(tc, ins, outs)
E     File "src/main.py:7, in tile_stack_wan_longf_mobilellm_kernel
E       schedule__run(tc, ins, outs)
E     File "src/schedule.py:119, in schedule__run
E       schedule__longf_layer(kit)
E     File "src/schedule.py:82, in schedule__longf_layer
E       hidden = longf_up__run(kit, s, ready, taken)
E     File "src/longf/up.py:14, in longf_up__run
E       last = nc.tensor.matmul(p, lhsT=w[:, f, m % 4 * 128:m % 4 * 128 + 128], rhs=sb[f"l_x1t{f // 3}"][:, f % 3, :], start=f == 0, stop=f == longf_config__KT - 1)
E   (The other workers' errors are in this exception's `raised`, and on stderr.)
1 failed
~~~

## Why

In the changed kernel Own.empty(1) reads PSUM bank 7 on the vector engine at line 64 of src/longf/output.py, after affine has fixed the counts in ready at line 63, so ready does not cover that read. Lines 11 and 12 of src/longf/up.py make the tensor engine wait for Own.emptied before the matmuls of m equal to 7. The changed kernel passed; without those lines worker 1 raised PsumBankConflict on bank 7, with PE synchronized only through DVE #311 and the read at #312. The runs do not isolate bank 6, the ring, the arena, the late send of y0_hi or block_collective. To carry away: emptying bank 7 in keep_own's earlier section, with ps[3] in its done table, passed; emptying it in the section of l_up passed with the wait on taken and failed without it.

Read before the verdict: src/common/arena.py:1-80, src/schedule.py:1-80, src/common/lines.py:1-78, src/common/stream.py:1-55, src/wan/weights.py:1-27, src/wan/plan.py:1-40, src/longf/plan.py:1-15, src/mobilellm/plan.py:1-23, src/landing.py:1-7, src/longf/up.py:1-21, src/mobilellm/project.py:40-99.
